# Will this change to a Trainium2 kernel pass its check?

The kernel runs 3 model parts in a row (retnet, t5enc, opt) on the 8 cores of one Trainium2 chip. It is written with Tile and Bass and kept as a source tree under src/, which a build step joins into one file. The check builds it, runs it in the instruction-level simulator with the race detector on, and compares the outputs with a reference. The source before the change passes.

## The change

~~~diff
--- a/src/opt/steps.py
+++ b/src/opt/steps.py
@@ -45,11 +45,14 @@
     L.net = Net(L.plan, L.block)
     make_plan(L)
     L.plan.trace(L.tc)
+def finish(L):
+    L.exchange.finish()
+    seen_by_sync(L.tc, L.exchange.counted, L.stream.counted)
 STEPS = {
     "tiles": lambda L: L.allocate(), "consts": state.constants, "late_consts": state.late_constants,
     "vectors": loads.load_vectors, "columns": state.turn_vectors,
     **{f"w_{key}": lambda L, key=key: L.w[key, 0].load_now() for key in "qkvo"},
-    "open": open_block, "close": lambda L: L.exchange.close(), "finish": lambda L: L.exchange.finish(),
+    "open": open_block, "close": lambda L: L.exchange.close(), "finish": finish,
     "table": lambda L: L.nc.scalar.preload_act_table_set("natural_log_exp_and_others"),
     "n": norm.normalize, "t": norm.turn_first, "plan": run_plan,
 }
--- a/src/schedule.py
+++ b/src/schedule.py
@@ -7,9 +7,9 @@
 from src.t5enc import plan as t5enc_plan
 from src.t5enc import steps as t5enc
 RETNET_TO_T5ENC = (
-    ("retnet", "hold"), ("t5enc", "load_attention"), ("retnet", "D1 D2 D3 D4 E5 close"),
-    ("t5enc", "gains x0 x1 x2 r0 k0,0 q0,0 k1,0 q1,0 x3"), ("retnet", "S0 S1 S2 S3"), ("t5enc", "x4 x5"),
-    ("retnet", "S4 S5"), ("t5enc", "load_out load_ffn r1 k0,1 open_first"),
+    ("retnet", "hold"), ("t5enc", "load_attention"), ("retnet", "D1 D2 D3 D4"), ("t5enc", "gains x0"),
+    ("retnet", "E5 close"), ("t5enc", "x1 x2 k0,0 r0 q0,0 k1,0 q1,0 x3"), ("retnet", "S0 S1 S2 S3"),
+    ("t5enc", "x4 x5"), ("retnet", "S4 S5"), ("t5enc", "load_out load_ffn k0,1 r1 open_first"),
 )
 keep_apart(
     retnet_plan.PLACES, "hr wdn wdn3 x1 x1_early hidT",
--- a/src/t5enc/plan.py
+++ b/src/t5enc/plan.py
@@ -33,5 +33,5 @@
         ("lo", 32, 2), ("ssown", 4 * HALF), ("ssall0", 4 * HALF), ("nmax", 32, 4), ("rsum", 32, 4)),
     within=(0, CONSTANTS),
 )
-SETS = {"acc": (7, 6), "turned": (4, 5), "down": (5, 6)}
+SETS = {"acc": (7, 6), "turned": (4, 5), "R": (3, 2), "down": (5, 6)}
 
--- a/src/t5enc/start.py
+++ b/src/t5enc/start.py
@@ -33,7 +33,7 @@
     ms = L.tile("ms", [P, TH], F32, slot=1)
     mean_square(nc, ms[:], L.ss[:, cols], EPS, 1.0)
     rsqrt_pow(nc, L.rstd[:, cols], ms[:], L.minus_half)
-    spread(L, split_rstd(L, L.rstd[:, cols], h), L.R[:, h * HALF : (h + 1) * HALF], "acc")
+    spread(L, split_rstd(L, L.rstd[:, cols], h), L.R[:, h * HALF : (h + 1) * HALF], "R")
 def split_rstd(L, rstd, slot=0):
     hi, lo = (L.tile(name, [P, TH], slot=slot) for name in ("hi", "lo"))
     split(L.nc, hi[:], lo[:], rstd)
~~~

## Review

The diff adds a key R to SETS in t5enc/plan.py, passes "R" to spread in t5enc/start.py, and calls seen_by_sync in opt/steps.py. This look asks where SETS, spread, seen_by_sync and the counted attributes are defined and used in src/.

~~~text
$ grep -rnE 'SETS|spread\(|seen_by_sync|\.counted|def psum|banks' src
src/retnet/plan.py:40:SETS = {"any": tuple(range(8)), "out": (0, 1, 2, 3)}
src/retnet/steps.py:7:from src.retnet.plan import PLACES, SETS
src/retnet/steps.py:20:        super().__init__(program, "retnet", 0, PLACES, SETS)
src/schedule.py:1:from src.common.arena import banks_apart, keep_apart
src/schedule.py:17:banks_apart(retnet_plan.SETS, "out", t5enc_plan.SETS, "turned acc")
src/schedule.py:27:banks_apart(t5enc_plan.SETS, "down", opt_plan.SETS, "acc t")
src/common/arena.py:35:def banks_apart(held, held_sets, early, early_sets):
src/common/arena.py:38:        assert not taken & {*early[name]}, f"{name} shares banks with {held_sets}"
src/common/arena.py:42:        self.psum = stack.enter_context(tc.tile_pool(name="banks", bufs=1, space=bass.MemoryType.PSUM))
src/common/arena.py:67:            banks, turn = self.sets[at], self.turns[at]
src/common/arena.py:69:            at = banks[turn % len(banks)]
src/common/arena.py:70:        banks = -(-prod(shape[1:]) * mybir.dt.size(dtype) // BANK_BYTES)
src/common/arena.py:71:        assert 0 <= at <= BANKS - banks, f"{name} reaches behind the last bank"
src/common/stream.py:40:        self.held, self.counted = [], {}
src/common/stream.py:54:        self.counted |= dict.fromkeys((sem.num for sem in batch.counts), marker)
src/common/order.py:13:def seen_by_sync(tc, *marks):
src/common/exchange.py:15:        self.tc, self.cc, self.counted = tc, cc, counted
src/common/exchange.py:21:        self.counted[sem.sem.num] = wait = self.cc.wait_inc(sem, n, **how)
src/common/exchange.py:86:        self.counted, self.blocks = {}, []
src/common/exchange.py:94:        self.block = Block(self.tc, cc, list(cc.sems[asked - sems :]), readers, self.counted)
src/opt/sums.py:6:def spread(L, key, layer, c, sums, opened, closed, res, biased):
src/opt/mlp.py:39:    return spread(L, "d", layer, c, sums, opened, closed, L.res[0][c], biased)
src/opt/state.py:10:from src.opt.plan import PLACES, ROTATING, SETS
src/opt/state.py:14:        super().__init__(program, "opt", 2, PLACES, SETS)
src/opt/plan.py:25:SETS = {"acc": (0, 1, 2, 3, 4), "s": (5, 6), "t": (7,)}
src/opt/plan.py:26:ROTATING = {"sm": 3, "p": 4, "pt": 2, "yp": 2, "acc": len(SETS["acc"]), "s": 1, "t": 1}
src/opt/steps.py:2:from src.common.order import seen_by_sync
src/opt/steps.py:17:    emit = lambda: seen_by_sync(L.tc, L.exchange.counted, L.stream.counted)
src/opt/outproj.py:15:    arrived, own = spread(L, "o", layer, c, sums, done, list(done.values()), L.res[1][c], prev)
src/t5enc/start.py:36:    spread(L, split_rstd(L, L.rstd[:, cols], h), L.R[:, h * HALF : (h + 1) * HALF], "acc")
src/t5enc/start.py:41:def spread(L, pair, out, bank):
src/t5enc/plan.py:36:SETS = {"acc": (7, 6), "turned": (4, 5), "down": (5, 6)}
src/t5enc/steps.py:8:from src.t5enc.plan import PLACES, SETS
src/t5enc/steps.py:26:        super().__init__(program, "t5enc", 1, PLACES, SETS)
src/t5enc/outproj.py:43:def rstd_spread(L, half, bank):
src/t5enc/outproj.py:44:    spread(L, L.second_pair, L.Rh[:, half * HALF : (half + 1) * HALF], bank)
src/t5enc/attention.py:40:        banks = [L.bank("PT", [P, 2, TT, E], BF, 4 + g) for g in range(2)]
src/t5enc/attention.py:45:                    nc.tensor.transpose(banks[g][:, a, rt, :], probs, L.flip[half(g), half(1 - g)])
src/t5enc/attention.py:49:            nc.scalar.copy(dst.bitcast(I32), banks[g][:].bitcast(I32))
~~~

R takes banks 3 and 2, which lie inside retnet's out (0, 1, 2, 3) of src/retnet/plan.py:40, and src/schedule.py:17 compares out with turned and acc alone. The hazards to settle are shared banks, a cyclic slot wait and the second seen_by_sync. This look asks how src/common/arena.py, seen around line 42, reuses a bank.

~~~text
$ cat -n src/common/arena.py | sed -n '1,80p'
1	from math import prod
2	from typing import NamedTuple
3	import concourse.bass as bass
4	from concourse import mybir
5	from src.common.hw import BF, F32
6	SBUF_BYTES = 212832
7	BANKS, BANK_BYTES = 8, 2048
8	GRAIN = 32
9	class Place(NamedTuple):
10	    at: int
11	    size: int
12	    slots: int
13	def lay(at, *rows):
14	    places = {}
15	    for name, size, *slots in rows:
16	        size = -(-size // GRAIN) * GRAIN
17	        places[name] = Place(at, size, slots[0] if slots else 1)
18	        at += size * places[name].slots
19	    return places
20	def plan(*floors, within=(0, SBUF_BYTES)):
21	    table = {}
22	    for floor in floors:
23	        clash = table.keys() & floor.keys()
24	        assert not clash, f"placed twice: {sorted(clash)}"
25	        table |= floor
26	    for name, p in table.items():
27	        assert within[0] <= p.at and p.at + p.size * p.slots <= within[1], f"{name} is outside of {within}"
28	    return table
29	def keep_apart(held, held_names, early, early_names):
30	    for old in held_names.split():
31	        for new in early_names.split():
32	            a, b = held[old], early[new]
33	            apart = a.at + a.size * a.slots <= b.at or b.at + b.size * b.slots <= a.at
34	            assert apart, f"{new} is filled while {old} is held"
35	def banks_apart(held, held_sets, early, early_sets):
36	    taken = {bank for name in held_sets.split() for bank in held[name]}
37	    for name in early_sets.split():
38	        assert not taken & {*early[name]}, f"{name} shares banks with {held_sets}"
39	class Arena:
40	    def __init__(self, tc, stack):
41	        self.sbuf = stack.enter_context(tc.tile_pool(name="arena", bufs=1))
42	        self.psum = stack.enter_context(tc.tile_pool(name="banks", bufs=1, space=bass.MemoryType.PSUM))
43	        self.serial = 0
44	    def label(self, name):
45	        self.serial += 1
46	        return f"{name}_{self.serial}"
47	    def window(self, places, sets=None):
48	        return Window(self, places, sets or {})
49	class Window:
50	    def __init__(self, arena, places, sets):
51	        self.arena, self.places, self.sets = arena, places, sets
52	        self.turns = dict.fromkeys([*places, *sets], 0)
53	    def tile(self, name, shape, dtype=BF, slot=None, skip=0):
54	        place = self.places[name]
55	        size = prod(shape[1:]) * mybir.dt.size(dtype) + skip
56	        assert size <= place.size, f"{name}: {size} bytes do not fit in {place.size}"
57	        if slot is None:
58	            slot = self.turns[name] % place.slots
59	            self.turns[name] += 1
60	        assert 0 <= slot < place.slots, f"{name} has no slot {slot}"
61	        label = self.arena.label(name)
62	        return self.arena.sbuf.tile(shape, dtype, name=label, tag=label, offset=place.at + slot * place.size + skip)
63	    def tiles(self, name, shape, dtype=BF):
64	        return [self.tile(name, shape, dtype, slot=i) for i in range(self.places[name].slots)]
65	    def bank(self, name, shape, dtype=F32, at="any"):
66	        if isinstance(at, str):
67	            banks, turn = self.sets[at], self.turns[at]
68	            self.turns[at] += 1
69	            at = banks[turn % len(banks)]
70	        banks = -(-prod(shape[1:]) * mybir.dt.size(dtype) // BANK_BYTES)
71	        assert 0 <= at <= BANKS - banks, f"{name} reaches behind the last bank"
72	        label = self.arena.label(f"ps_{name}")
73	        return self.arena.psum.tile(shape, dtype, name=label, tag=label, offset=at * BANK_BYTES)
~~~

The bank sets are known from the grep, and src/common/arena.py:66-69 takes the banks of a set in turn. This look follows the call to spread in the diff and asks which banks, tiles and engines src/t5enc/start.py uses for x0, r0 and r1, and in which order they are emitted.

~~~text
$ cat -n src/t5enc/start.py | sed -n '1,60p'
1	from src.common.consts import flipped_identity
2	from src.common.hw import D, F32, KT, OWN, P
3	from src.common.norms import mean_square, rsqrt_pow, split, square_sum
4	from src.common.pe import times_gains, turned, vector_columns
5	from src.t5enc.config import EPS, HALF, PAIRS, T, TH, TT
6	def start_tiles(L):
7	    nc = L.nc
8	    L.ones = L.tile("ones", [P, P])
9	    nc.vector.memset(L.ones[:], 1.0)
10	    L.flip = L.tile("flip", [P, P])
11	    flipped_identity(nc, L.flip, L.ones)
12	    L.xT = L.tile("xT", [P, KT, T])
13	    L.ss = L.tile("ms", [P, TT], F32, slot=0)
14	    L.R = L.tile("R", [P, T], F32)
15	    L.kT = L.tile("kT", [P, PAIRS, T])
16	    L.qT = L.tile("qT", [P, PAIRS, TT, P])
17	    L.v = L.tile("v", [P, TT, OWN])
18	    L.rstd = L.tile("rstd", [P, TT], F32)
19	def turn_gains(L):
20	    L.gT = vector_columns(L, "gT", L.gv, "acc")
21	    L.gT2 = vector_columns(L, "gT2", L.gv2, "acc")
22	def take(L, tt):
23	    nc, n = L.nc, KT // 2
24	    for part in range(2):
25	        pieces = [L.x[:, kt // 2, tt, kt % 2 * P : (kt % 2 + 1) * P] for kt in range(part * n, (part + 1) * n)]
26	        ps = turned(L, pieces, "turned")
27	        kts = slice(part * n, (part + 1) * n)
28	        times_gains(nc, L.xT[:, kts, tt * P : (tt + 1) * P], ps[:], L.gT[:, kts])
29	    junk = L.tile("junk", [P, D // OWN, OWN])
30	    square_sum(nc, junk[:], L.x[:, :, tt, :], L.ss[:, tt : tt + 1], D**-0.5)
31	def statistics(L, h):
32	    nc, cols = L.nc, slice(h * TH, (h + 1) * TH)
33	    ms = L.tile("ms", [P, TH], F32, slot=1)
34	    mean_square(nc, ms[:], L.ss[:, cols], EPS, 1.0)
35	    rsqrt_pow(nc, L.rstd[:, cols], ms[:], L.minus_half)
36	    spread(L, split_rstd(L, L.rstd[:, cols], h), L.R[:, h * HALF : (h + 1) * HALF], "acc")
37	def split_rstd(L, rstd, slot=0):
38	    hi, lo = (L.tile(name, [P, TH], slot=slot) for name in ("hi", "lo"))
39	    split(L.nc, hi[:], lo[:], rstd)
40	    return hi, lo
41	def spread(L, pair, out, bank):
42	    nc = L.nc
43	    ps = L.bank("R", [P, TH, P], F32, bank)
44	    for i in range(TH):
45	        for n, part in enumerate(pair):
46	            column = part[:, i : i + 1].broadcast_to([P, P])
47	            nc.tensor.matmul(ps[:, i, :], column, L.ident[:], start=n == 0, stop=n == 1)
48	    nc.scalar.copy(out, ps[:].rearrange("p a b -> p (a b)"))
~~~

src/t5enc/start.py:31-48 shows r writes L.R by spread: TensorE matmuls into a bank, then a scalar copy. The diff moves k0,0 before r0 and k0,1 before r1, so a read of L.R before its write is a hazard. This look asks where L.R, L.rstd and the banks are used in src/t5enc.

~~~text
$ grep -rnE 'L\.R\b|L\.rstd|"acc"|"turned"|"down"|\.bank\(|L\.ss\b|minus_half' src/t5enc
src/t5enc/down.py:11:    total = Sum(L, "down", [P, 2, q1 - q0], FT * CORES, lambda n: pair(*divmod(n, CORES)), "down", ends=False)
src/t5enc/start.py:13:    L.ss = L.tile("ms", [P, TT], F32, slot=0)
src/t5enc/start.py:14:    L.R = L.tile("R", [P, T], F32)
src/t5enc/start.py:18:    L.rstd = L.tile("rstd", [P, TT], F32)
src/t5enc/start.py:20:    L.gT = vector_columns(L, "gT", L.gv, "acc")
src/t5enc/start.py:21:    L.gT2 = vector_columns(L, "gT2", L.gv2, "acc")
src/t5enc/start.py:26:        ps = turned(L, pieces, "turned")
src/t5enc/start.py:30:    square_sum(nc, junk[:], L.x[:, :, tt, :], L.ss[:, tt : tt + 1], D**-0.5)
src/t5enc/start.py:34:    mean_square(nc, ms[:], L.ss[:, cols], EPS, 1.0)
src/t5enc/start.py:35:    rsqrt_pow(nc, L.rstd[:, cols], ms[:], L.minus_half)
src/t5enc/start.py:36:    spread(L, split_rstd(L, L.rstd[:, cols], h), L.R[:, h * HALF : (h + 1) * HALF], "acc")
src/t5enc/start.py:43:    ps = L.bank("R", [P, TH, P], F32, bank)
src/t5enc/plan.py:36:SETS = {"acc": (7, 6), "turned": (4, 5), "down": (5, 6)}
src/t5enc/outproj.py:10:        L.y1[half, m] = Sum(L, "y", [P, HALF], 2 * CORES, lambda i: mixed(*divmod(i, CORES)), "acc", ends=False)
src/t5enc/outproj.py:35:    tp = L.bank("total", [P, TH], F32, bank)
src/t5enc/attention.py:10:        self.S = [L.bank("S", [P, 2, 512], F32, 2 * a) for a in range(2)]
src/t5enc/attention.py:40:        banks = [L.bank("PT", [P, 2, TT, E], BF, 4 + g) for g in range(2)]
src/t5enc/attention.py:63:    acc = L.bank("mix", [P, HALF], F32, "acc")
src/t5enc/qkv.py:9:    total = Sum(L, which, [P, HALF], KT, lambda kt: (weights[:, kt, mine], L.xT[:, kt, cols]), "acc")
src/t5enc/qkv.py:13:    L.nc.vector.tensor_tensor(out=L.kT[:, pair, cols], in0=ps[:], in1=L.R[:, cols], op=ALU.mult)
src/t5enc/qkv.py:17:        in1=L.R[:, h * HALF : (h + 1) * HALF].rearrange("p (a b) -> p a b", b=P), op0=ALU.mult, op1=ALU.mult)
src/t5enc/qkv.py:19:    total = Sum(L, "v", [P, OWN], KT, lambda kt: (L.xT[:, kt, tt * P : (tt + 1) * P], L.wv[:, kt, :]), "acc")
src/t5enc/qkv.py:20:    return total.chunks(4, 0.52, lambda ps: times_rows(L.nc, L.v[:, tt, :], ps[:], L.rstd[:, tt : tt + 1]))
~~~

The grep before showed SETS at line 36 of src/t5enc/plan.py. The diff swaps the r and k steps, so this look asks what src/t5enc/qkv.py does in the k and q steps, if the projection lives there, as the names in the hunk suggest.

~~~text
$ cat -n src/t5enc/qkv.py | sed -n '1,50p'
1	from src.common.hw import ALU, KT, OWN, P
2	from src.common.pe import Sum, times_rows
3	from src.t5enc.config import HALF, TH
4	def project_kq(L, which, pair, h):
5	    weights = {"k": L.wk, "q": L.wq}[which]
6	    evacuate = {"k": _evacuate_k, "q": _evacuate_q}[which]
7	    cols = slice(h * HALF, (h + 1) * HALF)
8	    mine = slice(pair * P, (pair + 1) * P)
9	    total = Sum(L, which, [P, HALF], KT, lambda kt: (weights[:, kt, mine], L.xT[:, kt, cols]), "acc")
10	    return total.chunks(4, 0.79, lambda ps: evacuate(L, ps, pair, h))
11	def _evacuate_k(L, ps, pair, h):
12	    cols = slice(h * HALF, (h + 1) * HALF)
13	    L.nc.vector.tensor_tensor(out=L.kT[:, pair, cols], in0=ps[:], in1=L.R[:, cols], op=ALU.mult)
14	def _evacuate_q(L, ps, pair, h):
15	    L.nc.vector.scalar_tensor_tensor(
16	        out=L.qT[:, pair, h * TH : (h + 1) * TH, ::-1], in0=ps[:].rearrange("p (a b) -> p a b", b=P), scalar=0.125,
17	        in1=L.R[:, h * HALF : (h + 1) * HALF].rearrange("p (a b) -> p a b", b=P), op0=ALU.mult, op1=ALU.mult)
18	def project_v(L, tt):
19	    total = Sum(L, "v", [P, OWN], KT, lambda kt: (L.xT[:, kt, tt * P : (tt + 1) * P], L.wv[:, kt, :]), "acc")
20	    return total.chunks(4, 0.52, lambda ps: times_rows(L.nc, L.v[:, tt, :], ps[:], L.rstd[:, tt : tt + 1]))
~~~

src/t5enc/qkv.py:13 reads L.R[:, cols] in the k evacuation, and the diff puts k0,0 before r0, so an unwritten R is the weightiest risk so far. This look follows the step names to src/t5enc/steps.py and asks whether a step emits its whole work where its name stands, evacuation included.

~~~text
$ cat -n src/t5enc/steps.py | sed -n '1,80p'
1	from src.common.handover import HandOver
2	from src.common.hw import CORES, F32, OWN, P
3	from src.common.program import Layer
4	from src.common.steps import Fillers
5	from src.t5enc import attention, ffn, loads, outproj, qkv, start
6	from src.t5enc.config import FT, HALF, PAIRS, T, TT
7	from src.t5enc.down import down, late_rows
8	from src.t5enc.plan import PLACES, SETS
9	ATTENTION = """
10	addk1,1 addv0 addv1 addv2 addv3 addv4 addv5 addq0,1
11	u0,3.2 u1,3.2 u2,4.2 u3,4.2 u4,1.8 u5 drain t4 mix0,0
12	addq1,1 n5 s6 b6 fill0.8 t5 e6 fill0.8 mix1,0 last_up
13	s7 b7 e7 n6 drain u8 u9
14	o0,0,0 o0,0,1 X0,0 u10 o0,1,0 o0,1,1 X0,1 u11 ss0,6 mix0,1 t10 n11
15	"""
16	FFN = """
17	gate0,0,0 gate0,1,0 t11 up0,0,0 mix1,1 up0,1,0 chain0,7 close
18	open_second gate0,0,1 load_down up0,0,1 gate0,1,1 up0,1,1 spread0,4 hid0,0 hid0,1
19	o1,0,0 o1,0,1 X1,0 o1,1,0 o1,1,1 X1,1 gate0,2,0 up0,2,0 ss1,4 close
20	open_hidden gate0,2,1 up0,2,1 hid0,2 gate0,3 up0,3 hid0,3 gate0,4 up0,4 hid0,4
21	gate1,0 chain1,7 up1,0 spread1,4 hid1,0 gate1,1 up1,1 hid1,1 gate1,2 up1,2 hid1,2 gate1,3 up1,3 hid1,3 close
22	"""
23	LAST = "open_rows gate1,4 up1,4 hid1,4 hold_hidden"
24	class T5Encoder(Layer):
25	    def __init__(self, program):
26	        super().__init__(program, "t5enc", 1, PLACES, SETS)
27	        self.fill = Fillers()
28	        self.PT, self.y1, self.sq, self.gu = {}, {}, {}, {}
29	    def inlet(self):
30	        self.x = self.tile("x", [P, CORES, TT, OWN])
31	        self.xs = self.tile("xs", [P, TT, OWN])
32	        return HandOver([self.x], lambda b: self.x[:, :, b, :], lambda b: self.xs[:, b, :])
33	def open_first(L):
34	    L.u = attention.units(L)
35	    L.mixown = L.tile("mix", [P, PAIRS, T])
36	    L.mixall = L.tiles("mixall", [P, PAIRS, CORES, HALF])
37	    L.x1g, L.x1res = (L.tile(name, [P, 2, T]) for name in ("x1g", "x1res"))
38	    L.x1all = [L.tile("x1all0", [P, 2, CORES, HALF])]
39	    L.ssall = [L.tile("ssall0", [CORES, 2, HALF])]
40	    L.exchange.open([*L.mixall, L.x1all[0], L.ssall[0]], sems=7)
41	def open_second(L):
42	    L.Rh = L.tile("Rh", [P, T], F32)
43	    places = [[("hidall0", j) for j in range(FT)], [("hidall1", j) for j in range(FT - 1)] + [("hidall1_last", 0)]]
44	    L.hidall = [[L.tile(name, [P, CORES, HALF], slot=j) for name, j in half] for half in places]
45	    L.x1all.append(L.tile("x1all1", [P, 2, CORES, HALF]))
46	    L.ssall.append(L.tile("ssall1", [CORES, 2, HALF]))
47	    L.hidden_block = L.exchange.open([*L.hidall[0][:2], L.x1all[1], L.ssall[1]], sems=5)
48	def open_hidden(L):
49	    L.hidden_block = L.exchange.open(L.hidall[0][2:] + L.hidall[1], sems=8, stream="hidden")
50	def open_rows(L):
51	    L.rows_block = L.exchange.open([*L.next.tiles, *late_rows(L)], sems=7, stream="rows")
52	def now(L, chunks):
53	    for _, emit in chunks:
54	        emit()
55	STEPS = {
56	    "open_first": open_first, "open_second": open_second, "open_hidden": open_hidden, "open_rows": open_rows,
57	    "close": lambda L: L.exchange.close(),
58	    "tiles": start.start_tiles, "load_gains": loads.load_gains, "load_attention": loads.load_attention,
59	    "load_out": loads.load_output_weights, "load_ffn": loads.load_ffn, "last_up": loads.load_last_up,
60	    "load_down": loads.load_down,
61	    "gains": start.turn_gains, "x": start.take, "r": start.statistics,
62	    "k": lambda L, pair, h: now(L, qkv.project_kq(L, "k", pair, h)),
63	    "q": lambda L, pair, h: now(L, qkv.project_kq(L, "q", pair, h)),
64	    "addk": lambda L, pair, h: L.fill.add(qkv.project_kq(L, "k", pair, h)),
65	    "addq": lambda L, pair, h: L.fill.add(qkv.project_kq(L, "q", pair, h)),
66	    "addv": lambda L, tt: L.fill.add(qkv.project_v(L, tt)),
67	    "fill": lambda L, budget: L.fill.run(budget), "drain": lambda L: L.fill.drain(),
68	    "u": attention.unit_step, "s": lambda L, i: L.u[i].scores(), "b": lambda L, i: L.u[i].bias_max(),
69	    "e": lambda L, i: L.u[i].exp(), "n": lambda L, i: L.u[i].normalize(), "t": lambda L, i: L.u[i].transpose(),
70	    "mix": attention.mix, "o": outproj.project_mix, "X": outproj.finish_x1, "ss": outproj.square_sums,
71	    "chain": outproj.rstd_chain, "spread": outproj.rstd_spread,
72	    "gate": ffn.gate, "up": ffn.up, "hid": ffn.hidden, "D": down,
73	    "hold_hidden": lambda L: L.stream.hold(L.hidden_rows), "hold_rows": lambda L: L.stream.hold(L.next.arrival),
74	}
~~~

src/t5enc/qkv.py:9-10 returns total.chunks(4, 0.79, ...) from Sum, imported from src/common/pe.py, and R is read in the callback at line 13. This look asks when that callback is emitted relative to the step that follows in the list.

~~~text
$ cat -n src/common/pe.py | sed -n '1,80p'
1	from src.common.hw import ACT, ALU, BF, F32, P
2	def accumulate(nc, out, pairs, first=True, last=True):
3	    pairs = list(pairs)
4	    for i, (weights, moving) in enumerate(pairs):
5	        one = nc.tensor.matmul(out, weights, moving, start=first and i == 0, stop=last and i == len(pairs) - 1)
6	    return one
7	def product(layer, name, shape, pairs, at="any"):
8	    ps = layer.bank(name, shape, F32, at)
9	    layer.last_mm = accumulate(layer.nc, ps[:], pairs)
10	    return ps
11	class Sum:
12	    def __init__(self, layer, name, shape, n, pair, at="any", ends=True):
13	        self.layer, self.bank = layer, lambda: layer.bank(name, shape, F32, at)
14	        self.n, self.pair, self.ends = n, pair, ends
15	        self.done, self.ps = 0, None
16	    def open(self):
17	        if self.ps is None:
18	            self.ps = self.bank()
19	        return self.ps
20	    def run(self, count=None):
21	        self.open()
22	        end = self.n if count is None else self.done + count
23	        pairs = map(self.pair, range(self.done, end))
24	        one = accumulate(self.layer.nc, self.ps[:], pairs, self.done == 0, self.ends and end == self.n)
25	        self.done, self.layer.last_mm = end, one
26	        return one
27	    def chunks(self, count, cost, finish):
28	        def emit():
29	            self.run(count)
30	            if self.done == self.n:
31	                finish(self.ps)
32	        return [(cost, emit)] * (self.n // count)
33	def warm_up(nc, out, zeros, n):
34	    for _ in range(n):
35	        nc.tensor.matmul(out, zeros[:, 0:P], zeros[:], start=True, stop=True)
36	def turn(nc, out, pieces, ident):
37	    for i, src in enumerate(pieces):
38	        n, m = src.shape
39	        one = nc.tensor.transpose(out[0:m, i, 0:n], src, ident[0:n, 0:n])
40	    return one
41	def turned(layer, pieces, at="any"):
42	    ps = layer.bank("turned", [P, len(pieces), P], BF, at)
43	    turn(layer.nc, ps, pieces, layer.ident)
44	    return ps
45	def columns_of(rows, n):
46	    return [rows[:, j::n] for j in range(n)]
47	def vector_columns(layer, name, rows, at):
48	    pieces = [rows[:]] if rows.shape[0] > 1 else columns_of(rows, rows.shape[1] // P)
49	    n = max(rows.shape[0], len(pieces))
50	    ps = layer.bank(name, [P, n, 2] if len(pieces) > 1 else [P, 1, n], BF, at)
51	    out = layer.tile(name, [P, n], F32)
52	    if len(pieces) > 1:
53	        for i, src in enumerate(pieces):
54	            layer.nc.tensor.transpose(ps[:, i, 0:1], src, layer.ident[0:1, 0:1])
55	        layer.nc.vector.tensor_copy(out[:], ps[:, :, 0])
56	    else:
57	        layer.nc.tensor.transpose(ps[:, 0, :], pieces[0], layer.ident[0:n, 0:n])
58	        layer.nc.vector.tensor_copy(out[:], ps[:, 0, :])
59	    return out
60	def times_gains(nc, out, ps, gains):
61	    shape = [P, ps.shape[1], ps.shape[2]]
62	    return nc.vector.tensor_tensor(out=out, in0=ps, in1=gains.unsqueeze(2).to_broadcast(shape), op=ALU.mult)
63	def gains_and_bias(nc, out, ps, gain, bias, on_act=False):
64	    if on_act:
65	        return nc.scalar.activation(out, ps, ACT.Identity, bias=bias, scale=gain)
66	    return nc.vector.tensor_scalar(out, ps, gain, bias, ALU.mult, ALU.add)
67	def times_rows(nc, out, ps, factor, function=ACT.Copy):
68	    return nc.scalar.activation(out, ps, function, scale=factor)
~~~

src/t5enc/steps.py:62 emits k whole and src/common/pe.py:31 calls the evacuation in it, so on those lines k0,0 reads R ahead of r0. Another open hazard is R on banks 3 and 2 of out. Following out and the names in the RETNET_TO_T5ENC hunk, this look asks which retnet steps hold these banks.

~~~text
$ grep -rnE '"out"|"D":|"S":|"E":|"hold":|\.bank\(|Sum\(|product\(|\("wdn|hidT|\("hr"|tokens|split\(\)|at=L' src/retnet
src/retnet/start.py:56:    sem = {n: L.tc.alloc_semaphore("start_" + n) for n in "turned moved summed squares landed".split()}
src/retnet/start.py:57:    v, g = ([L.bank(n, [P, DV]) for _ in FIRST] for n in "vg")
src/retnet/start.py:58:    qk = [L.bank("qk", [P, 4, P]) for _ in range(2)]
src/retnet/project.py:10:            L.qk_ps[b] = L.bank("qk", [P, 4, P])
src/retnet/project.py:15:    return product(L, name, [P, DV], [(xt(L, b, c, j), w[:, c, j, :]) for c, j in TILES])
src/retnet/plan.py:12:SCALARS = "bn mv ve negm rstd shift ss2 mse2 rs2".split()
src/retnet/plan.py:23:    lay(TURNED, ("wdn", BLOCK_T, 3)),
src/retnet/plan.py:28:    lay(PROJ, ("hr", MIX, NB), ("x1r5", X1), ("hid", 2 * DV, 2)),
src/retnet/plan.py:32:    lay(R7, ("x1r_early", X1, 2), ("xs", 2 * NB * OWN), ("wdn3", BLOCK_T), ("x1_early", 4 * OWN, 2)),
src/retnet/plan.py:34:    lay(R7 + 17472, ("hidT", 2 * DV, NB)),
src/retnet/plan.py:40:SETS = {"any": tuple(range(8)), "out": (0, 1, 2, 3)}
src/retnet/steps.py:21:        by_block = "v_ps g_ps qk_ps qk V sg st_ps pT mix_ps ln mixg mixT o_ps x1 x1b x1s x1r rs2 u_ps hid hidT d_ps"
src/retnet/steps.py:22:        for name in by_block.split():
src/retnet/steps.py:39:    L.hr = L.tiles("hr", [P, CORES, NE, P])
src/retnet/steps.py:57:    "D": ffn.down_proj, "E": ffn.last_down_proj, "S": ffn.store,
src/retnet/steps.py:58:    "hold": lambda L: L.stream.hold(L.hidden_rows),
src/retnet/outproj.py:7:    L.o_ps[b] = product(L, "o", [P, OWN], [(L.mr[b][:, h, j, :], L.wo[:, h, j, :]) for h, j in tiles])
src/retnet/attention.py:12:    L.st_ps[b] = [L.bank("scores", [P, 4, P]) for _ in range(0, b + 1, 4)]
src/retnet/attention.py:24:    L.mix_ps[b] = product(L, "mix", [P, DV], [(L.pT[b][:, d, :], L.V[b - d][:]) for d in range(b + 1)])
src/retnet/ffn.py:17:    L.u_ps[b] = product(L, "u", [P, DV], [(x1(c, j), L.wup[:, c, j, :]) for c in range(CORES) for j in range(NJ)])
src/retnet/ffn.py:22:    L.hidT[b] = turn_rows(L, L.hid[b], "hidT", slot=b)
src/retnet/ffn.py:26:        L.hidden_rows = L.ffn_block.gather((slots(L.hr[b][:, :, js]), rows(L.hidT[b][:, js])))
src/retnet/ffn.py:30:    return Sum(L, "d", [P, cols.stop - cols.start], len(tiles), lambda i: pair(*tiles[i]), "out")
src/retnet/loads.py:30:    return [Load(n, None, *_start_load(L, n), queue) for queue, names in queues for n in names.split()]
src/retnet/loads.py:38:    quarters = [*L.tiles("wdn", [P, 2, NE, OWN]), L.tile("wdn3", [P, 2, NE, OWN])]
~~~

src/retnet/ffn.py:30 shows that the d sums use out, and src/retnet/steps.py:57 maps D, E and S to that file; who lies over R's bytes was not shown. This look asks when D, E and S use banks 2 and 3, and on which engine.

~~~text
$ cat -n src/retnet/ffn.py | sed -n '12,75p'
12	    mean_square(nc, mse[:], ss[:], EPS_RMS)
13	    L.rs2[b] = L.tile("rs2", [P, 1], F32)
14	    rsqrt_pow(nc, L.rs2[b][:], mse[:], L.minus_half)
15	def up_proj(L, b):
16	    x1 = lambda c, j: L.x1r[b][:, c, j * P : (j + 1) * P].bitcast(BF)
17	    L.u_ps[b] = product(L, "u", [P, DV], [(x1(c, j), L.wup[:, c, j, :]) for c in range(CORES) for j in range(NJ)])
18	def gelu(L, b):
19	    L.hid[b] = L.tile("hid", [P, DV])
20	    times_rows(L.nc, L.hid[b][:], L.u_ps[b][:], L.rs2[b][:], ACT.Gelu_apprx_tanh)
21	def turn_hid(L, b):
22	    L.hidT[b] = turn_rows(L, L.hid[b], "hidT", slot=b)
23	def share_hid(L, b):
24	    n = NE // 2
25	    for js in (slice(0, n), slice(n, NE)) if b == NB - 1 else (slice(0, NE),):
26	        L.hidden_rows = L.ffn_block.gather((slots(L.hr[b][:, :, js]), rows(L.hidT[b][:, js])))
27	def _down(L, b, cols):
28	    tiles = [(c, j) for js in (range(NE // 2), range(NE // 2, NE)) for c in range(CORES) for j in js]
29	    pair = lambda c, j: (L.hr[b][:, c, j, :], L.wdn[c][:, j, cols])
30	    return Sum(L, "d", [P, cols.stop - cols.start], len(tiles), lambda i: pair(*tiles[i]), "out")
31	def down_proj(L, b):
32	    cols = slice(0, OWN)
33	    total = _down(L, b, cols)
34	    total.run()
35	    finish(L, b, total.ps, cols)
36	def last_down_proj(L, b):
37	    halves = [slice(0, OWN // 2), slice(OWN // 2, OWN)]
38	    sums = [_down(L, b, cols) for cols in halves]
39	    for one in sums:
40	        one.run(one.n // 2)
41	    for one, cols in zip(sums, halves):
42	        one.run()
43	        finish(L, b, one.ps, cols)
44	def finish(L, b, ps, cols):
45	    L.nc.vector.tensor_tensor(out=L.next.own(b)[:, cols], in0=ps[:], in1=L.x1[b][:, cols], op=ALU.add)
46	    L.next.give(L.rows_block, b, cols.start, cols.stop)
47	def store(L, b):
48	    L.output.store(b, L.next.landing(b))
~~~

The placement of R and the treatment of a tile read before any write are still open. src/common/arena.py:62 and 73 make tiles through pool.tile with an offset, so this look asks where lib/concourse speaks of reads of unwritten tiles, overlaps and releases.

~~~text
$ grep -rnE '[Uu]ninit|unwritten|before (it|any|being)? ?(is )?(written|write)|never written|[Rr]ead.before|no writer|[Dd]eadlock|overlap.*(tile|release)|release.*overlap' lib/concourse
(library or docs, not printed)
~~~

src/retnet/ffn.py:27-48 shows the d sums in D and E through out, with S as a store, and in the diff E5 stands ahead of r0; lib/concourse/tile_scheduler.py:119-146 raises deadlocks, and no rule for unwritten reads was shown. This look asks how lib/concourse treats a tile read before its first write, given R in qkv.py:13.

~~~text
$ grep -rnE '(raise|assert|Error|warn|f"|").*([Uu]ninitiali[sz]ed|[Uu]nwritten|not (been )?written|never written|[Rr]ead.{0,20}before|[Ss]tale read|reads? (of )?(freed|released|stale))|def .*(uninit|unwritten|stale|read_before)|(uninit|unwritten|poison)[a-z_]*:.*(bool|set)' lib/concourse
(library or docs, not printed)
~~~

lib/concourse/timeline_sim.py:176 and lib/concourse/bass_interp_rust.pyi:453 show a check for uninitialized reads that is on by default; those lines did not show a rule for reused bytes. Among the open points are R's bytes and whether x0 ahead of E5 writes held bytes. Following R7 in src/retnet/plan.py, this look asks how both plans lay these tiles.

~~~text
$ grep -rnE '^    lay\(|\b(R7|PROJ|TURNED|CONSTANTS|HALF|T)\b.* = |_plan\.PLACES|\("(R|xT|gT|kT|junk)",' src
src/retnet/config.py:2:T, H, DK, DV = 768, 8, 256, 512
src/retnet/start.py:28:    L.xT = dict(zip(FIRST, L.tiles("xT", [P, CORES, NJ, P])))
src/retnet/plan.py:9:TURNED = VALUES + 3 * X1
src/retnet/plan.py:10:PROJ = TURNED + 24672
src/retnet/plan.py:14:    lay(R1, ("own_rows", 1056), ("ones", 2 * P), ("ga8", 2 * OWN)),
src/retnet/plan.py:15:    lay(R1 + 2048, ("xown", 2 * LATER_WORDS)),
src/retnet/plan.py:16:    lay(R1 + 3 * MIX,
src/retnet/plan.py:18:    lay(R1, ("mr", MIX, NB)),
src/retnet/plan.py:19:    lay(R3, ("wo", 2 * H * NE * OWN), ("wup", 2 * CORES * NJ * DV)),
src/retnet/plan.py:20:    lay(VALUES, ("V", 2 * DV, NB), ("qk", 8 * P, NB)),
src/retnet/plan.py:21:    lay(VALUES, ("x1r", X1, 3)),
src/retnet/plan.py:22:    lay(TURNED, ("xT", BLOCK_T, len(FIRST)), ("xall", 2 * CORES * LATER_WORDS)),
src/retnet/plan.py:23:    lay(TURNED, ("wdn", BLOCK_T, 3)),
src/retnet/plan.py:24:    lay(TURNED + 4 * BLOCK_T + 2048, ("x1", 4 * OWN, NB - 2)),
src/retnet/plan.py:25:    lay(PROJ,
src/retnet/plan.py:28:    lay(PROJ, ("hr", MIX, NB), ("x1r5", X1), ("hid", 2 * DV, 2)),
src/retnet/plan.py:29:    lay(LATE,
src/retnet/plan.py:32:    lay(R7, ("x1r_early", X1, 2), ("xs", 2 * NB * OWN), ("wdn3", BLOCK_T), ("x1_early", 4 * OWN, 2)),
src/retnet/plan.py:33:    lay(R7 + 17472, ("fade", 4 * NB * P), ("sg", 2 * DV, 3)),
src/retnet/plan.py:34:    lay(R7 + 17472, ("hidT", 2 * DV, NB)),
src/retnet/plan.py:35:    lay(R7 + 23616,
src/schedule.py:15:    retnet_plan.PLACES, "hr wdn wdn3 x1 x1_early hidT",
src/schedule.py:16:    t5enc_plan.PLACES, "x xs xT wk wq wv Z kT qT v junk ones flip gv gv2 gT gT2 ms rstd hi lo")
src/schedule.py:25:    t5enc_plan.PLACES, "hidall1 hidall1_last wd x1res yown late_rows more_rows last_rows", opt_plan.PLACES,
src/common/floor.py:7:R7 = 181248
src/common/floor.py:8:CONSTANTS = 212544
src/opt/config.py:2:T = 384
src/opt/plan.py:7:    lay(R5, ("w0", REGION), ("w3", REGION)),
src/opt/plan.py:8:    lay(R4, ("w1", REGION), ("hid", 4 * HT * P, CHUNKS)),
src/opt/plan.py:9:    lay(R1, ("w2", REGION), ("sm", 4 * T, 3), ("p", 2 * T, 4), ("pt", 4 * T, 2), ("h_src", 4 * P, CHUNKS)),
src/opt/plan.py:10:    lay(R5 + REGION, ("xn_full", 2 * D, 2)),
src/opt/plan.py:11:    lay(R6, ("rows", 2 * D, CHUNKS)),
src/opt/plan.py:12:    lay(R2 + 20480, ("h", 2 * D, CHUNKS), ("m", 12 * P, CHUNKS), ("mix", 8 * P, CHUNKS)),
src/opt/plan.py:13:    lay(R3 + 15872, ("res1", 4 * OWN, CHUNKS), ("q_t", 4 * P, CHUNKS), ("bias", 8 * OWN), ("mask", 4 * T)),
src/opt/plan.py:14:    lay(R4 + 45056, ("k_t0", 4 * T), ("v0", 2 * CHUNKS * OWN), ("yp", D, 2), ("xn", 2 * OWN, CHUNKS)),
src/opt/plan.py:15:    lay(R7 + 12288, ("res0", 4 * OWN, CHUNKS)),
src/opt/plan.py:16:    lay(R7 + 17472,
src/opt/plan.py:19:    lay(R7 + 25664,
src/t5enc/config.py:3:T = 768
src/t5enc/config.py:5:HALF = T // 2
(67 lines in all)
~~~

The lines show that src/schedule.py:15-16 keeps xT, junk, ms and gT apart from hr, wdn, wdn3, x1, x1_early and hidT, but does not list R. The t5enc rows did not print, so R's bytes stay unknown. k0,0 reads R at qkv.py:13 before r0 writes it at start.py:48. Does the check report that read?

## Verdict

1. The change puts k0,0 before r0 and k0,1 before r1, moves gains and x0 ahead of E5, gives spread banks 3 and 2, and adds seen_by_sync to finish.
2. src/t5enc/steps.py:52-54 and 62 emit k whole. src/common/pe.py:28-31 calls the evacuation after the last chunk, so src/t5enc/qkv.py:13 reads L.R[:, cols] inside k.
3. src/t5enc/start.py:36 and 48 write that half of R in r. Formerly r0 preceded k0,0 and r1 preceded k0,1, which made the read follow the write. Now each of these two reads is emitted before its write.
4. Banks: out is (0, 1, 2, 3), and src/schedule.py:17 does not check R. src/retnet/ffn.py:30-48 uses out in D and E, S is a store, and E5 stands before r0, so no out sum is opened after R. The release wait was not read.
5. x0 before E5: src/schedule.py:15-16 keeps the tiles of x0 and gains apart from the held ones. The added seen_by_sync was not opened and stays open, as do R's own bytes.
6. The read of R weighs most. lib/concourse/bass_interp_rust.pyi:453 has uninitialized-read checks on by default. A bad read is likely; wrong values from reused bytes remain possible.

Forecast: bad read.

## The check

~~~text
tile_stack_retnet_t5enc_opt.py: 50 modules, 2330 lines
E   concourse.bass_interp.WorkerFailure: Worker process crashed during simulation: 4 (exit code 1), 5 (exit code 1), 6 (exit code 1), 7 (exit code 1), 8 (exit code 1)
E   Worker 4 raised RuntimeError: Attempt to read data for sbuf tensor R_252_1800 (id: 203) accessed memory that's potentially conflicting with
E     - hidT_277_1907 (debug: Some(OpDebugInfo(OpDebugInfoData { op_name: None, tensorizer_id: None, filename: Some("tile_stack_retnet_t5enc_opt.py"), lineno: Some(83), bass_funcname: Some("common_arena__Window.tile"), kernel_name: Some("test_tile_stack_retnet_t5enc_opt:timed_kernel"), 
E     - hidT_284_1941 (debug: Some(OpDebugInfo(OpDebugInfoData { op_name: None, tensorizer_id: None, filename: Some("tile_stack_retnet_t5enc_opt.py"), lineno: Some(83), bass_funcname: Some("common_arena__Window.tile"), kernel_name: Some("test_tile_stack_retnet_t5enc_opt:timed_kernel"), 
E    [len(self.mem_ids) = 709]
E   caused by RuntimeError: in instruction I-2335: OpDebugInfo(OpDebugInfoData { op_name: None, tensorizer_id: None, filename: Some("tile_stack_retnet_t5enc_opt.py"), lineno: Some(2187), bass_funcname: Some("t5enc_qkv___evacuate_k"), kernel_name: Some("test_tile_stack_retnet_t5enc_opt:timed_kernel"), 
E   (The other workers' errors are in this exception's `raised`, and on stderr.)
1 failed
~~~

## Finding the cause

The run answered that the read of R is reported: I-2335 in t5enc_qkv___evacuate_k found bytes of hidT_277 and hidT_284 in R_252. This look, from the RETNET_TO_T5ENC hunk, asks how the changed lines of src/schedule.py stand, so that r0 and r1 can be put ahead of their readers.

~~~text
$ cat -n src/schedule.py | sed -n '1,60p'
1	from src.common.arena import banks_apart, keep_apart
2	from src.common.steps import run
3	from src.opt import plan as opt_plan
4	from src.opt import steps as opt
5	from src.retnet import plan as retnet_plan
6	from src.retnet import steps as retnet
7	from src.t5enc import plan as t5enc_plan
8	from src.t5enc import steps as t5enc
9	RETNET_TO_T5ENC = (
10	    ("retnet", "hold"), ("t5enc", "load_attention"), ("retnet", "D1 D2 D3 D4"), ("t5enc", "gains x0"),
11	    ("retnet", "E5 close"), ("t5enc", "x1 x2 k0,0 r0 q0,0 k1,0 q1,0 x3"), ("retnet", "S0 S1 S2 S3"),
12	    ("t5enc", "x4 x5"), ("retnet", "S4 S5"), ("t5enc", "load_out load_ffn k0,1 r1 open_first"),
13	)
14	keep_apart(
15	    retnet_plan.PLACES, "hr wdn wdn3 x1 x1_early hidT",
16	    t5enc_plan.PLACES, "x xs xT wk wq wv Z kT qT v junk ones flip gv gv2 gT gT2 ms rstd hi lo")
17	banks_apart(retnet_plan.SETS, "out", t5enc_plan.SETS, "turned acc")
18	T5ENC_TO_OPT = (
19	    ("opt", "tiles vectors"), ("t5enc", t5enc.LAST), ("opt", "w_q w_k table columns0 columns1"),
20	    ("t5enc", "D0 D1 D2 hold_rows"), ("opt", "w_v w_o consts n0"), ("t5enc", "close"), ("opt", "open"),
21	    ("t5enc", "D3"), ("opt", "t0 n1"), ("t5enc", "D4"), ("opt", "t1 n2"), ("t5enc", "D5,0,2 D5,1,2"),
22	    ("opt", "t2 late_consts"),
23	)
24	keep_apart(
25	    t5enc_plan.PLACES, "hidall1 hidall1_last wd x1res yown late_rows more_rows last_rows", opt_plan.PLACES,
26	    "rows xn_full w0 h m mix hid stats res1 bias mask eps bn mv rstd first_gb first_gb32 vrow vcol own_gb own_gb32")
27	banks_apart(t5enc_plan.SETS, "down", opt_plan.SETS, "acc t")
28	ORDER = (
29	    ("retnet", "begin"), ("retnet", retnet.ATTENTION), ("retnet", retnet.FFN),
30	    ("t5enc", "tiles load_gains"), ("retnet", retnet.LAST),
31	    *RETNET_TO_T5ENC,
32	    ("t5enc", t5enc.ATTENTION), ("t5enc", t5enc.FFN),
33	    *T5ENC_TO_OPT,
34	    ("opt", "plan finish close"),
35	)
36	def trace(layers):
37	    steps = {"retnet": retnet.STEPS, "t5enc": t5enc.STEPS, "opt": opt.STEPS}
38	    for name, order in ORDER:
39	        run(layers[name], order, steps[name])
~~~

The message names hidT under R, and R's placement was not printed before. This look, from SETS in the diff of src/t5enc/plan.py, asks where R lies and whether hidT of src/retnet/plan.py:34 covers it.

~~~text
$ cat -n src/t5enc/plan.py | sed -n '1,37p'
1	from src.common.arena import lay, plan
2	from src.common.floor import CONSTANTS, R1, R2, R3, R4, R5, R6, R7
3	from src.common.hw import CORES, D, KT, OWN, P
4	from src.t5enc.config import FT, HALF, PAIRS, T, TT, ZW
5	ALL_HALF = 2 * CORES * HALF
6	ROWS = 2 * D
7	OWNED = R7 + 8256
8	PLACES = plan(
9	    lay(R1, ("x", TT * ROWS)),
10	    lay(R1, ("mixall", PAIRS * ALL_HALF, 2)),
11	    lay(R1, ("hidall1", ALL_HALF, FT - 1)),
12	    lay(R2, ("xT", 2 * KT * T)),
13	    lay(R2, ("wd", 2 * CORES * FT * OWN), ("x1all1", 2 * ALL_HALF)),
14	    lay(R3, ("wk", 2 * KT * OWN), ("wq", 2 * KT * OWN), ("wv", 2 * KT * OWN)),
15	    lay(R3 + 8192, ("gs", 4 * HALF, 2), ("us", 4 * HALF, 2), ("ge", 4 * HALF, 2), ("hid", 2 * HALF, 4)),
16	    lay(R4,
17	        ("kT", 2 * PAIRS * T), ("qT", 2 * PAIRS * T), ("v", 2 * TT * OWN), ("Z", 2 * ZW, 4),
18	        ("SB", 4 * T, 3), ("P", 2 * T, 4), ("PT", 4 * TT * HALF, 2)),
19	    lay(R4, ("hidall0", ALL_HALF, FT)),
20	    lay(R4 + 45056, ("Rh", 4 * T), ("hidall1_last", ALL_HALF)),
21	    lay(R5, ("wg", 2 * KT * FT * P), ("wu", 2 * 12 * FT * P), ("wu_late", 2 * 4 * FT * P)),
22	    lay(R6, ("x1all0", 2 * ALL_HALF)),
23	    lay(R7, ("junk", ROWS)),
24	    lay(R7, ("wo", 2 * KT * OWN)),
25	    lay(R7 + ROWS, ("late_rows", ROWS)),
26	    lay(OWNED, ("xs", 2 * TT * OWN), ("x1res", 4 * T), ("mix", 2 * PAIRS * T), ("x1g", 4 * T), ("R", 4 * T)),
27	    lay(OWNED + 6144, ("yown", 2 * OWN, 4)),
28	    lay(OWNED + 9216, ("last_rows", ROWS // 2, 2), ("more_rows", ROWS)),
29	    lay(OWNED + 12288, ("ssall1", 4 * HALF)),
30	    lay(OWNED + 15360,
31	        ("sq", 2 * HALF, 2), ("flip", 2 * P), ("ones", 2 * P), ("gT", 4 * KT), ("gT2", 32), ("gv", 2 * P),
32	        ("gv2", 2 * OWN), ("ms", 32, 2), ("rstd", 32), ("newton", 32, 3), ("rstdh", 32), ("hi", 32, 2),
33	        ("lo", 32, 2), ("ssown", 4 * HALF), ("ssall0", 4 * HALF), ("nmax", 32, 4), ("rsum", 32, 4)),
34	    within=(0, CONSTANTS),
35	)
36	SETS = {"acc": (7, 6), "turned": (4, 5), "R": (3, 2), "down": (5, 6)}
~~~

The added seen_by_sync in finish was left open by the lines read so far. This look, from the hunk of src/opt/steps.py and the definition at src/common/order.py:13, asks what that call emits.

~~~text
$ cat -n src/common/order.py | sed -n '1,40p'
1	from concourse import mybir
2	SYNC = mybir.DependencyInfo(mybir.DependencyClass.Sync, mybir.DependencyReason.DATA)
3	def instruction(one):
4	    return one if isinstance(one, mybir.Instruction) else one.ins
5	def after(tc, later, earlier, reason):
6	    tc.add_manual_dep(instruction(later), instruction(earlier).name, SYNC, reason=reason)
7	def after_all(tc, later, earlier, reason):
8	    for one in earlier:
9	        after(tc, later, one, reason)
10	def engine_waits(tc, engine, sem, count, name):
11	    with tc.tile_critical(name=name, done={}):
12	        engine.wait_ge(sem, count)
13	def seen_by_sync(tc, *marks):
14	    here = tc.nc.sync.nop()
15	    for mark in marks:
16	        after_all(tc, here, mark.values(), "ahead of the kernel's end")
17	    return here
~~~

The finish step passes L.exchange.counted to seen_by_sync after L.exchange.finish(). This look, from src/common/exchange.py:86 in the earlier grep, asks what the marks in counted are.

~~~text
$ cat -n src/common/exchange.py | sed -n '10,89p'
10	def slots(ap):
11	    names = " ".join("abcdef"[: len(ap.shape) - 2])
12	    return ap if len(ap.shape) == 3 else ap.rearrange(f"p r {names} -> p r ({names})")
13	class Block:
14	    def __init__(self, tc, cc, sems, readers, counted):
15	        self.tc, self.cc, self.counted = tc, cc, counted
16	        self.readers, self.free = sems[:readers], sems[readers:]
17	        self.reading, self.sends = {}, 0
18	    def take(self):
19	        return self.free.pop(0)
20	    def _count(self, sem, n, **how):
21	        self.counted[sem.sem.num] = wait = self.cc.wait_inc(sem, n, **how)
22	        return wait
23	    def _reader(self, count):
24	        if not self.readers:
25	            return None
26	        sem = self.readers[self.sends % len(self.readers)]
27	        self.sends += 1
28	        if sem in self.reading:
29	            self._count(sem, self.reading[sem], block_collective=True)
30	        self.reading[sem] = count
31	        return sem
32	    def settle(self):
33	        for sem, count in self.reading.items():
34	            self._count(sem, count, block_collective=True)
35	        self.reading = {}
36	    def gather(self, *pairs, sem=None, pattern=TO_ALL, tracked=False):
37	        sem = self.take() if sem is None else sem
38	        count = 0
39	        for dst, src in pairs:
40	            read = None if tracked else self._reader(self.tc.nc.gpsimd.remote_dma_broadcast_local_sem_inc)
41	            count += self.cc.remote_dma_broadcast_einops(dst, src, remote_sem=sem, local_sem=read, repeat=pattern)
42	        return self._count(sem, count, acquire=[dst for dst, _ in pairs])
43	    def arrive(self, sem, masks, tiles):
44	        return self._count(sem, sum(mask.bit_count() for mask in masks), acquire=tiles)
45	    def send(self, transfers, read=None):
46	        if read is None:
47	            read = self._reader(sum(mask.bit_count() for *_, mask in transfers(0)))
48	        for arm in self.tc.SwitchCoreId([ENG.Pool], n=128):
49	            self._send_from(arm, transfers(arm.logical % CORES), read)
50	    def _send_from(self, arm, transfers, read):
51	        fused = []
52	        for x, src, dst, sem, mask in transfers:
53	            to = address(arm, x)
54	            there = bass.Dst(dst, rid=to.rid, pnc=to.pnc, write_sem=sem.sem)
55	            fused.append(bass.RemoteDMATransfer(srcs=[bass.Src(src)], dsts=[there], dma_engine_mask=mask))
56	        if fused:
57	            self.cc.remote_dma_fused(fused, local_sem=read)
58	    def has_read(self, sem, masks, sources):
59	        self._count(sem, sum(mask.bit_count() for mask in masks), acquire_for_writing=sources)
60	    def pair(self, dst, src, sem):
61	        self.send(lambda rank: [(1, src, dst, sem, ANY)])
62	        return self.arrive(sem, [ANY], [dst])
63	    def share(self, buf, src, sem):
64	        self.send(lambda rank: [(x, src, buf[:, 0, rank // 2], sem, mask) for x, mask in SHARE.items()])
65	        return self.arrive(sem, SHARE.values(), [buf[:, 0]])
66	    def forward(self, buf, sem):
67	        halves = [buf[:, side].rearrange("p q f -> p (q f)") for side in range(2)]
68	        self.send(lambda rank: [(1, halves[0], halves[1], sem, ANY)])
69	        return self.arrive(sem, [ANY], [buf[:, 1]])
70	    def scatter(self, buf, src, part, sem, read):
71	        pairs = lambda rank, x: (src[:, (rank ^ x) // 2, part], buf[:, x // 2 - 1, part])
72	        self.send(lambda rank: [(x, *pairs(rank, x), sem, mask) for x, mask in SWAP.items()], read=read)
73	        self.has_read(read, SWAP.values(), [src[:, :, part]])
74	        return self.arrive(sem, SWAP.values(), [buf[:, :, part]])
75	    def to_rank0(self, buf, src):
76	        sem = self.take()
77	        for arm in self.tc.SwitchCoreId([ENG.Pool], n=128):
78	            if rank := arm.logical % CORES:
79	                self._send_from(arm, [(rank, src, buf[:, rank], sem, engines_to(rank))], None)
80	            else:
81	                others = range(1, CORES)
82	                self.arrive(sem, [engines_to(x) for x in others], [buf[:, x] for x in others])
83	class Exchange:
84	    def __init__(self, tc):
85	        self.tc, self.guard, self.block, self.begun = tc, None, None, False
86	        self.counted, self.blocks = {}, []
87	    def open(self, outs, sems, stream=None, readers=0):
88	        assert self.guard is None, "close the block before"
89	        asked = sems if self.begun else RING
~~~

src/common/exchange.py:20-22 shows that counted holds the last wait_inc per semaphore, but the lines end before finish, so its effect was not shown. src/t5enc/plan.py:26 lays R in OWNED and R7 + 17472 holds hidT. This look asks what finish and close do with the semaphores of counted.

~~~text
$ cat -n src/common/exchange.py | sed -n '86,145p'
86	        self.counted, self.blocks = {}, []
87	    def open(self, outs, sems, stream=None, readers=0):
88	        assert self.guard is None, "close the block before"
89	        asked = sems if self.begun else RING
90	        self.begun = True
91	        self.guard = self.tc.collective(
92	            replica_groups=GROUPS, shared_outs=[t[:] for t in outs], sems=asked, stream=stream)
93	        cc = self.guard.__enter__()
94	        self.block = Block(self.tc, cc, list(cc.sems[asked - sems :]), readers, self.counted)
95	        self.blocks.append(self.block)
96	        return self.block
97	    def close(self):
98	        self.guard.__exit__(None, None, None)
99	        self.guard = None
100	    def finish(self):
101	        for block in self.blocks:
102	            block.settle()
103	            assert not block.free, "a block asked for more semaphores than it used"
~~~

src/common/order.py:13-17 emits a SyncE nop that depends on the given marks. The diff adds such a call to finish, and the grep found an older one at src/opt/steps.py:17. This look asks what that older one does and how run_plan, finish and close stand together.

~~~text
$ cat -n src/opt/steps.py | sed -n '1,60p'
1	from src.common.hw import CORES, P
2	from src.common.order import seen_by_sync
3	from src.opt import loads, norm, state
4	from src.opt.attention import attention
5	from src.opt.config import CHUNKS, LAYERS, READERS, WINDOWS
6	from src.opt.mlp import down, up
7	from src.opt.net import Net
8	from src.opt.outproj import out_proj
9	from src.opt.qkv import qkv
10	from src.opt.sums import combine
11	def store(L, c, n, arrived):
12	    dst = L.output.out[c * P : (c + 1) * P, :].rearrange("t (b q i f) -> t i q b f", b=2, q=CORES // 2, i=2)[:, n]
13	    src = L.h[c][:].rearrange("p s (q b) i f -> p (s q) b i f", b=2)[:, :, :, n]
14	    emit = lambda: [L.output.copy(dst[:, :, b], src[:, :, b], engine) for b, engine in enumerate(("sync", "scalar"))]
15	    L.plan.add(f"store.1.{c}.{n}", "SP", 0.6, [arrived], emit, lat=2.0)
16	def see_what_is_over(L, op):
17	    emit = lambda: seen_by_sync(L.tc, L.exchange.counted, L.stream.counted)
18	    L.plan.add("seen", "SP", 3.0, [op], emit)
19	def make_plan(L):
20	    w, prev = L.w, [None] * CHUNKS
21	    h_ready = [[]] * CHUNKS
22	    for layer in range(LAYERS):
23	        if layer:
24	            start, end = WINDOWS["qkvo", 1]
25	            for n, key in enumerate("qkvo"):
26	                window = [start + (end - start) * k / 4 for k in (n, n + 1)]
27	                w[key, layer].plan(window, L.users["prompt"])
28	        done = [qkv(L, layer, c, h_ready[c]) for c in range(CHUNKS)]
29	        w["up", layer].plan(WINDOWS["up", layer], L.users["qkvo", 0] if layer else ())
30	        mixed = [attention(L, layer, c, done) for c in range(CHUNKS)]
31	        post = [out_proj(L, layer, c, mixed[c], prev[c]) for c in range(CHUNKS)]
32	        hids = [up(L, layer, c, post[c][0]) for c in range(CHUNKS)]
33	        w["down", layer].plan(WINDOWS["down", layer], L.users["up", 0] if layer else ())
34	        if layer:
35	            see_what_is_over(L, hids[-1][0][-1])
36	        partials = [down(L, layer, c, hids[c], post[c][1]) for c in range(CHUNKS)]
37	        sums = [combine(L, layer, c, *partials[c]) for c in range(CHUNKS)]
38	        h_ready, prev = [gathered for gathered, _ in sums], [biased for _, biased in sums]
39	    for c in range(CHUNKS):
40	        for n, arrived in enumerate(sums[c][0]):
41	            store(L, c, n, arrived)
42	def open_block(L):
43	    L.block = L.exchange.open(L.received(), sems=READERS + 45, stream="opt", readers=READERS)
44	def run_plan(L):
45	    L.net = Net(L.plan, L.block)
46	    make_plan(L)
47	    L.plan.trace(L.tc)
48	def finish(L):
49	    L.exchange.finish()
50	    seen_by_sync(L.tc, L.exchange.counted, L.stream.counted)
51	STEPS = {
52	    "tiles": lambda L: L.allocate(), "consts": state.constants, "late_consts": state.late_constants,
53	    "vectors": loads.load_vectors, "columns": state.turn_vectors,
54	    **{f"w_{key}": lambda L, key=key: L.w[key, 0].load_now() for key in "qkvo"},
55	    "open": open_block, "close": lambda L: L.exchange.close(), "finish": finish,
56	    "table": lambda L: L.nc.scalar.preload_act_table_set("natural_log_exp_and_others"),
57	    "n": norm.normalize, "t": norm.turn_first, "plan": run_plan,
58	}
~~~

R at src/t5enc/plan.py:26 and hidT at src/retnet/plan.py:34 meet in R7, and the message names both. Since x0 and gains now precede E5 and its close, this look asks which retnet tiles lie under junk, gT and ms, from the lay at R7 + 23616 in the earlier grep.

~~~text
$ cat -n src/retnet/plan.py | sed -n '1,42p'
1	from src.common.arena import lay, plan
2	from src.common.floor import CONSTANTS, R1, R3, R7
3	from src.common.hw import CORES, KT, OWN, P
4	from src.retnet.config import DK, DV, FIRST, H, LATER_WORDS, NB, NE, NJ, X1_WORDS
5	BLOCK_T = 2 * KT * P
6	MIX = 2 * H * NE * P
7	X1 = 2 * CORES * X1_WORDS
8	VALUES = 81920
9	TURNED = VALUES + 3 * X1
10	PROJ = TURNED + 24672
11	LATE = R7 - 5952
12	SCALARS = "bn mv ve negm rstd shift ss2 mse2 rs2".split()
13	PLACES = plan(
14	    lay(R1, ("own_rows", 1056), ("ones", 2 * P), ("ga8", 2 * OWN)),
15	    lay(R1 + 2048, ("xown", 2 * LATER_WORDS)),
16	    lay(R1 + 3 * MIX,
17	        ("xr", 3 * CORES * OWN * 2), ("cs", 2 * NB * P, 2), ("gap", 4 * NB * P), ("zero", 1024), ("squares", 1024)),
18	    lay(R1, ("mr", MIX, NB)),
19	    lay(R3, ("wo", 2 * H * NE * OWN), ("wup", 2 * CORES * NJ * DV)),
20	    lay(VALUES, ("V", 2 * DV, NB), ("qk", 8 * P, NB)),
21	    lay(VALUES, ("x1r", X1, 3)),
22	    lay(TURNED, ("xT", BLOCK_T, len(FIRST)), ("xall", 2 * CORES * LATER_WORDS)),
23	    lay(TURNED, ("wdn", BLOCK_T, 3)),
24	    lay(TURNED + 4 * BLOCK_T + 2048, ("x1", 4 * OWN, NB - 2)),
25	    lay(PROJ,
26	        ("wq", 2 * KT * DK), ("wk", 2 * KT * DK), ("wv", 2 * KT * DV), ("wg", 2 * KT * DV),
27	        ("turn", 2 * NB * P, 2), ("rope", 8 * P, 4)),
28	    lay(PROJ, ("hr", MIX, NB), ("x1r5", X1), ("hid", 2 * DV, 2)),
29	    lay(LATE,
30	        ("pT", 2 * NB * P, 2), ("mixg", 2 * DV, 2), *((name, 32, 2) for name in SCALARS),
31	        ("gaT", 64), ("own_cols", 32), ("sums", 64), ("ss", 32), ("ss_later", 32), ("mse", 32)),
32	    lay(R7, ("x1r_early", X1, 2), ("xs", 2 * NB * OWN), ("wdn3", BLOCK_T), ("x1_early", 4 * OWN, 2)),
33	    lay(R7 + 17472, ("fade", 4 * NB * P), ("sg", 2 * DV, 3)),
34	    lay(R7 + 17472, ("hidT", 2 * DV, NB)),
35	    lay(R7 + 23616,
36	        ("mixT", 2 * DV, 4), ("x1s", 2 * X1_WORDS, 3), ("x1b", 2 * OWN, 2), ("x1junk", 2 * OWN),
37	        ("rs", 32), ("rv", 32), ("leps", 32), ("mse16", 32)),
38	    within=(0, CONSTANTS),
39	)
40	SETS = {"any": tuple(range(8)), "out": (0, 1, 2, 3)}
~~~

The lines show R at src/t5enc/plan.py:26 over the end of hidT at src/retnet/plan.py:34, finish settling blocks without clearing counted, and retnet's mixT at R7 + 23616 over t5enc's small tiles; nothing printed ties those tiles to the failure. Does putting r0 ahead of k0,0 and r1 ahead of k0,1 let the kernel pass?

The message names R_252 read by t5enc_qkv___evacuate_k while its bytes were last written through hidT. src/t5enc/steps.py:62 emits k whole, so src/t5enc/qkv.py:13 multiplies by L.R inside k0,0. The write of that half is the scalar copy at src/t5enc/start.py:48, called from line 36 in r0. src/schedule.py:11 of the change puts k0,0 before r0, and line 12 puts k0,1 before r1, so both evacuations read R ahead of its write. R is the last tile of the row laid at OWNED (src/t5enc/plan.py:26), inside the range of hidT (src/retnet/plan.py:34), so the first read found retnet's hidden rows. k0,1 would likely fail in the same way. The moved gains and x0, the banks for R and the added seen_by_sync are not what the message names.

~~~diff
--- a/src/schedule.py
+++ b/src/schedule.py
@@ -8,8 +8,8 @@
 from src.t5enc import steps as t5enc
 RETNET_TO_T5ENC = (
     ("retnet", "hold"), ("t5enc", "load_attention"), ("retnet", "D1 D2 D3 D4"), ("t5enc", "gains x0"),
-    ("retnet", "E5 close"), ("t5enc", "x1 x2 k0,0 r0 q0,0 k1,0 q1,0 x3"), ("retnet", "S0 S1 S2 S3"),
-    ("t5enc", "x4 x5"), ("retnet", "S4 S5"), ("t5enc", "load_out load_ffn k0,1 r1 open_first"),
+    ("retnet", "E5 close"), ("t5enc", "x1 x2 r0 k0,0 q0,0 k1,0 q1,0 x3"), ("retnet", "S0 S1 S2 S3"),
+    ("t5enc", "x4 x5"), ("retnet", "S4 S5"), ("t5enc", "load_out load_ffn r1 k0,1 open_first"),
 )
 keep_apart(
     retnet_plan.PLACES, "hr wdn wdn3 x1 x1_early hidT",
~~~

The check likely passes: each k evacuation then reads an R half that r has already written, so the hidT conflict in R is gone. The early x0, the R banks 3 and 2 and the added seen_by_sync stay in and likely cause no new failure.

~~~text
tile_stack_retnet_t5enc_opt.py: 50 modules, 2330 lines
Relative error of output 0 in the simulator: 4.518e-03
Relative error of output 1 in the simulator: 6.231e-03
Relative error of output 2 in the simulator: 7.880e-03
1 passed
~~~

## Why

The changed order in src/schedule.py put k0,0 before r0 and k0,1 before r1. A k step emits its evacuation within itself (src/t5enc/steps.py:52-54 and 62), and src/t5enc/qkv.py:13 reads half of R there; the r step writes that half through the copy at src/t5enc/start.py:48. The failing run named R_252, read in t5enc_qkv___evacuate_k, as potentially conflicting with hidT_277 and hidT_284. The kernel passed once r0 and r1 again preceded k0,0 and k0,1, with the early x0, the R banks and the added seen_by_sync kept. That patch restored both pairs together, so the runs do not isolate whether k0,1 ahead of r1 would fail alone. In these runs, the order with k0,0 and k0,1 ahead of the r steps for their halves of R failed, and the order with those r steps first held.

Read before the verdict: src/common/arena.py:1-80, src/t5enc/start.py:1-60, src/t5enc/qkv.py:1-50, src/t5enc/steps.py:1-80, src/common/pe.py:1-80, src/retnet/ffn.py:12-75.
